# Will this change to a Trainium2 kernel pass its check?

The kernel runs 3 model parts in a row (stable3, qwenmoe, mobilellm) on the 8 cores of one Trainium2 chip. It is written with Tile and Bass and kept as a source tree under src/, which a build step joins into one file. The check builds it, runs it in the instruction-level simulator with the race detector on, and compares the outputs with a reference. The source before the change passes.

## The change

~~~diff
--- a/src/common/arena.py
+++ b/src/common/arena.py
@@ -15,7 +15,7 @@
     "silu4": ([128, 144], F32), "hid4": ([128, 3, 48], BF16), "y2": ([48, 144], BF16),
     "gotf": ([96, 4, 144], BF16), "gq": ([48, 1922], BF16), "mt_all": ([128, 8, 54], BF16), "ss_all": ([8, 48], F32), "h4a": ([128, 8, 48], BF16),
     "h4b": ([128, 48], BF16), "got4": ([96, 4, 144], BF16),
-    "out0": ([96, 2560], BF16), "out1": ([96, 1152], BF16), "out1b": ([96, 896], BF16), "out2": ([48, 1152], BF16),
+    "out0": ([96, 2048], BF16), "out0b": ([96, 512], BF16), "out1": ([96, 1152], BF16), "out1b": ([96, 896], BF16), "out2": ([48, 1152], BF16),
 }
 ZONES = {
     "low": {
--- a/src/common/exchange.py
+++ b/src/common/exchange.py
@@ -5,9 +5,9 @@
 from src.common.kit import CORES, F32
 from src.mobilellm.config import LOWER, UPPER
 LANDINGS = {
-    "y0 parts": ("got1",), "h2": ("ht2", "ss2_all"), "y1 parts": ("gotf",), "qkv parts": ("gq",), "row parts": ("got2", "got_o"), "mix": ("mt_all",),
-    "h4": ("h4a", "h4b"), "h4 sums": ("ss_all",), "rest parts": ("got2",), "rows": ("out0", "out1"), "mlp parts": ("got4",), "rest rows": ("out1b",),
-    "y2 rows": ("out2",),
+    "y0 parts": ("got1",), "h2": ("ht2", "ss2_all"), "y1 parts": ("gotf",), "qkv parts": ("gq",), "row parts": ("got2",), "mix": ("mt_all",),
+    "h4": ("h4a", "h4b"), "h4 sums": ("ss_all",), "rows": ("out0", "out1"), "rest parts": ("got2", "got_o"), "mlp parts": ("got4",),
+    "rest rows": ("out0b", "out1b"), "y2 rows": ("out2",),
 }
 class Exchange:
     def __init__(self, kit):
--- a/src/common/stream.py
+++ b/src/common/stream.py
@@ -39,8 +39,8 @@
             self.loads[i].after = max(self.loads[i].after, self.loads[i - 1].after)
     def issue(self, upto, hold=None):
         sync = self.kit.nc.sync
-        if hold:
-            hold[0].wait(sync, hold[1])
+        for line, count in hold or ():
+            line.wait(sync, count)
         last = self.loads.index(self.by_name[upto])
         while self.issued <= last:
             ld = self.loads[self.issued]
--- a/src/mobilellm/attend.py
+++ b/src/mobilellm/attend.py
@@ -28,7 +28,7 @@
         here, there = slice(64 * g, 64 * g + 64), slice(64 - 64 * g, 128 - 64 * g)
         out += deal(kit, [(*done, tiles[here, :, g:g + 2, :], cols[here, :, 0:3:2, :]), (*done, tiles[there, :, 2 * g, :], cols[here, :, 1, :])], name)
     return out
-def run(kit):
+def run(kit, upto):
     mem = kit.mem
     with section(kit, "mo_attend") as sec:
         halves, summed, v_folded = queries.add(kit)
@@ -38,5 +38,8 @@
         scored = softmax.scores(kit, ready)
         shown = softmax.turn(kit, *softmax.probabilities(kit, scored, scale))
         names = ("gq", "stat", "qk", "v_new", "qt", "turn", "sparse", "kt", "p", "pb", "pt", "dg", "pn", "mt", "gain2", "tab16", "tab32", "minus_half")
-        ends(sec, mix(kit, shown), *(mem[t] for t in names), *(mem.bank[b] for b in {*QK, V, SS, FLIP, ROT, SCORES, MIX, PN}))
+        mixed = mix(kit, shown)
+        kit.stream.issue(upto, hold=mixed)
+        kit.fill.ends(sec)
+        ends(sec, mixed, *(mem[t] for t in names), *(mem.bank[b] for b in {*QK, V, SS, FLIP, ROT, SCORES, MIX, PN}))
 
--- a/src/mobilellm/mlp.py
+++ b/src/mobilellm/mlp.py
@@ -7,7 +7,8 @@
 from src.common.rms import inv_root
 from src.common.warm import warm
 from src.mobilellm.config import D, HID, TILES
-GATE, UP, SUM, SCALE, DOWN = 0, 1, 2, 3, (4, 7)
+GATE, UP, SUM, DOWN = 0, 1, 2, (4, 7)
+SCALE = slice(64, 112)
 def scale(kit):
     nc, mem, st = kit.nc, kit.mem, kit.mem["stat"]
     pe, dve, pool = (kit.lines[n] for n in ("pe", "dve", "pool"))
@@ -27,12 +28,12 @@
         stream.free(mm, f"mo_{name}")
         if name == "gate":
             kit.lines["dve"].wait(nc.tensor, diag)
-            spread = kit.lines["pe"].inc(nc.tensor.matmul(mem.bank[SCALE][:, 0:48], lhsT=kit.c32["ones"][:48, :], rhs=mem["rdiag"][:],
+            spread = kit.lines["pe"].inc(nc.tensor.matmul(mem.bank[SUM][:, SCALE], lhsT=kit.c32["ones"][:48, :], rhs=mem["rdiag"][:],
                                                           start=True, stop=True))
     return spread
 def hidden(kit, spread):
     mem, act, dve, freed, stream = kit.mem, kit.lines["act"], kit.lines["dve"], kit.lines["freed"], kit.stream
-    [(_, at)] = deal(kit, [(kit.lines["pe"], spread, mem["r4"][:], mem.bank[SCALE][:, 0:48])])
+    [(_, at)] = deal(kit, [(kit.lines["pe"], spread, mem["r4"][:], mem.bank[SUM][:, SCALE])])
     r3 = mem["r4"][:].rearrange("p (o t) -> p o t", o=1).broadcast_to([128, HID, 48])
     scaled = [times(kit, mem[f"{name}4"][:].rearrange("p (m t) -> p m t", m=HID), mem.bank[b][:, 0:144].rearrange("p (m t) -> p m t", m=HID), r3,
                     (dve, at), (freed, stream.count_of(f"mo_{name}"))) for name, b in (("gate", GATE), ("up", UP))]
@@ -53,11 +54,10 @@
 def run(kit):
     mem = kit.mem
     with section(kit, "mo_mlp") as sec:
-        warm(kit, DOWN[0], 8)
         spread = sums(kit, scale(kit))
         hid = hidden(kit, spread)
         warm(kit, DOWN[0], 1)
         shown = store(kit, DOWN, down(kit, hid), mem["part4"])
         names = ("h4a", "h4b", "ss_all", "stat", "minus_half", "rdiag", "r4", "gate4", "up4", "silu4", "hid4", "part4", "gain2", "tab16", "tab32")
-        ends(sec, shown, *(mem[t] for t in names), *(mem.bank[b] for b in (GATE, UP, SUM, SCALE, *DOWN)))
+        ends(sec, shown, *(mem[t] for t in names), *(mem.bank[b] for b in (GATE, UP, SUM, *DOWN)))
 
--- a/src/mobilellm/out.py
+++ b/src/mobilellm/out.py
@@ -2,7 +2,7 @@
 from src.common.lines import section
 from src.mobilellm.config import ROWS_MINE, SEQ, TILES, both
 OUT, SUM = 3, 4
-def run(kit):
+def run(kit, upto):
     nc, mem, stream = kit.nc, kit.mem, kit.stream
     pe, act, dve, freed = (kit.lines[n] for n in ("pe", "act", "dve", "freed"))
     x2, pay, sq = mem["x2"], mem["pay"], mem["sq4"]
@@ -21,6 +21,7 @@
         paid = dve.inc(nc.vector.tensor_tensor(out=pay[:], in0=x2[:], in1=gain, op=ALU.mult))
         dve.wait(nc.scalar, added)
         squared = act.inc(nc.scalar.activation(out=sq[:], in_=x2[:], func=ACT.Square))
+        stream.issue(upto, hold=[(dve, paid)])
         act.wait(nc.tensor, squared)
         for i, (first, rows) in enumerate(ROWS_MINE):
             mm = nc.tensor.matmul(mem.bank[SUM][0:1, 0:48], lhsT=kit.c32["ones"][:rows, 0:1], rhs=sq[:rows, i, :], start=i == 0, stop=i == 1)
--- a/src/mobilellm/project.py
+++ b/src/mobilellm/project.py
@@ -45,13 +45,13 @@
     pq = mem["pq"]
     with section(kit, "mo_project") as sec:
         folded, scaled, squared = features(kit)
-        stream.issue(upto, hold=(kit.lines["pe"], folded))
         warm(kit, SPARE, 4)
         done, sums = products(kit, scaled, squared)
         jobs = [(*at, pq[:, 384 * c:384 * c + width], mem.bank[b][:112, 0:width]) for c, (at, b, width) in enumerate(zip(done, PROJECT, (384, 384, 192)))]
         shown = deal(kit, jobs[:2])
         shown += deal(kit, [(*sums, pq[:48, SUMS:SUMS + 2].bitcast(F32), mem.bank[SQ][:48, 0:1])], "act")
         shown += deal(kit, jobs[2:])
+        stream.issue(upto, hold=shown)
         ends(sec, shown, *(mem[t] for t in ("gotf", "xt", "xg", "sq3", "pq", "ga", "gain2", "tab16", "tab32")),
              *(mem.bank[b] for b in (*PROJECT, XT)))
 
--- a/src/mobilellm/queries.py
+++ b/src/mobilellm/queries.py
@@ -3,7 +3,6 @@
 from src.common.kit import ACT, ALU, F32
 from src.common.products import fold
 from src.common.rms import inv_root
-from src.common.warm import warm
 from src.mobilellm.config import FLIP, NEW, PQ_AT, QK, ROT, SCORES, SEQ, SS, SUMS, V
 def add(kit):
     nc, mem, pe = kit.nc, kit.mem, kit.lines["pe"]
@@ -31,12 +30,12 @@
         line.wait(nc.tensor, count)
     op, ps = flip(kit, FLIP, [qk[:, 128 * j:128 * j + 128] for j in range(3)], 128)
     flips = pe.inc(op)
-    warm(kit, ROT, 1)
+    kit.fill.take(1)
     [(_, flipped)] = deal(kit, [(pe, flips, mem["qt"][:], ps[:, 0:384].rearrange("p (j c b) -> p j c b", j=3, c=4)[:, :, :, 0:SEQ])])
     dve.wait(nc.tensor, flipped)
     turned = pe.inc(nc.tensor.matmul(mem.bank[ROT][:, 0:72], lhsT=mem["turn"][:], rhs=mem["qt"][:].rearrange("p j c b -> p (j c b)"),
                                      start=True, stop=True))
-    warm(kit, SCORES, 2)
+    kit.fill.take(2)
     rot = mem.bank[ROT][:, 0:72].rearrange("p (j c b) -> p j c b", j=3, c=4)
     shown = []
     for g, name in enumerate(("dve", "act")):
--- a/src/mobilellm/softmax.py
+++ b/src/mobilellm/softmax.py
@@ -13,7 +13,8 @@
             mm = nc.tensor.matmul(mem.bank[SCORES][32 * a:32 * a + 32, 0:KEYS], lhsT=mem["sparse"][:, first:first + 32], rhs=mem["kt"][:, i, 0:KEYS],
                                   start=r == 0, stop=i + BAND >= PAIRS or r == BAND - 1, skip_group_check=True, tile_position=(0, 32 * a))
     scored = kit.lines["pe"].inc(mm)
-    warm(kit, ROT, 5)
+    kit.fill.take(4)
+    warm(kit, ROT, 2)
     return scored
 def compact(ap):
     return ap.rearrange("p (a w) -> p a w", a=4)[:, :, 0:6 * BAND]
--- a/src/qwenmoe/down.py
+++ b/src/qwenmoe/down.py
@@ -1,7 +1,6 @@
-from src.common.evacuate import deal
 from src.common.halves import beside, blocks, spot
 from src.common.products import along
-from src.qwenmoe.config import A, B, DOWN_A, DOWN_B, EXPERTS, HID
+from src.qwenmoe.config import B, DOWN_A, DOWN_B, EXPERTS, HID
 def pieces(first, width):
     out, a = [], first
     while a < first + width:
@@ -37,28 +36,9 @@
             stream.free(mm, load)
     return done
 def seed(kit):
+    mm = None
     for bank, (first, width) in zip(DOWN_B, B):
         for at, n, src, wide in pieces(first, width):
-            along(kit, [kit.mem.bank[bank][:96, at:at + wide]], kit.mem["place"][:, n, :], [kit.mem["y0"][:, src:src + wide]], at == 0, False)
-def matmuls(kit, experts=range(EXPERTS)):
-    nc, mem, pe, stream = kit.nc, kit.mem, kit.lines["pe"], kit.stream
-    done = []
-    for e in experts:
-        load = f"qw_down_b{e}"
-        w = stream.wait(nc.tensor, load)
-        def some(m, which, stop=False):
-            outs = [mem.bank[DOWN_B[i]][:96, 0:B[i][1]] for i in which]
-            rows = [w[:HID[m], m, B[i][0] - A:B[i][0] - A + B[i][1]] for i in which]
-            return along(kit, outs, mem["hid2"][:HID[m], 3 * e + m, :], rows, False, stop)
-        if e < EXPERTS - 1:
-            mm = [some(m, range(len(B))) for m in range(3)][-1][-1]
-        else:
-            for i in range(len(B)):
-                mm = [some(m, [i], m == 2) for m in range(3)][-1][-1]
-                done += [(pe, pe.inc(mm))] if i < len(B) - 1 else [(kit.lines["freed"], stream.count_of(load))]
-        stream.free(mm, load)
-    return done
-def store(kit, done):
-    mem = kit.mem
-    return deal(kit, [(line, count, mem["part_b"][:, a - A:a - A + width], mem.bank[b][:96, 0:width]) for (line, count), (a, width), b in zip(done, B, DOWN_B)])
+            [mm] = along(kit, [kit.mem.bank[bank][:96, at:at + wide]], kit.mem["place"][:, n, :], [kit.mem["y0"][:, src:src + wide]], at == 0, False)
+    return mm
 
--- /dev/null
+++ b/src/qwenmoe/fill.py
@@ -0,0 +1,52 @@
+from src.common.evacuate import deal
+from src.common.products import along
+from src.qwenmoe import down
+from src.qwenmoe.config import A, B, DOWN_B, EXPERTS, HID
+from src.stable3 import rest as stable3_rest
+class Fill:
+    def __init__(self, kit):
+        self.kit, self.steps, self.done, self.shown, self.touched = kit, [], {}, None, {}
+        banks = [f"bank{b}" for b in DOWN_B]
+        self.steps.append((("place", "y0", *banks), None, lambda: down.seed(kit)))
+        for e in range(EXPERTS):
+            order = [(m, i) for i in range(len(B)) for m in range(3)] if e == EXPERTS - 1 else [(m, i) for m in range(3) for i in range(len(B))]
+            for n, (m, i) in enumerate(order):
+                self.steps.append((("hid2", banks[i]), f"qw_down_b{e}" if n == len(order) - 1 else None, lambda e=e, m=m, i=i: self.product(e, m, i)))
+        for i in range(8):
+            names = (f"bank{stable3_rest.BANK}", *(("hid1",) if i else ("x_all", "tab16")))
+            self.steps.append((names, "st_rest" if i == 7 else None, lambda i=i: stable3_rest.step(kit, i)))
+    def product(self, e, m, i):
+        kit, (first, width) = self.kit, B[i]
+        w = kit.stream.wait(kit.nc.tensor, f"qw_down_b{e}")
+        [mm] = along(kit, [kit.mem.bank[DOWN_B[i]][:96, 0:width]], kit.mem["hid2"][:HID[m], 3 * e + m, :],
+                     [w[:HID[m], m, first - A:first - A + width]], False, e == EXPERTS - 1 and m == 2)
+        if e == EXPERTS - 1 and m == 2 and i == 0:
+            self.done[0] = (kit.lines["pe"], kit.lines["pe"].inc(mm))
+        return mm
+    def take(self, count):
+        kit, names = self.kit, set()
+        for touched, freed, step in self.steps[:count]:
+            mm = step()
+            names |= {*touched}
+            if freed:
+                kit.stream.free(mm, freed)
+                done = {f"qw_down_b{EXPERTS - 1}": 1, "st_rest": 2}.get(freed)
+                self.done[done] = (kit.lines["freed"], kit.stream.count_of(freed))
+        steps, self.steps = self.steps[:count], self.steps[count:]
+        if steps:
+            self.shown = (kit.lines["freed"], kit.stream.count_of(freed)) if freed else (kit.lines["pe"], kit.lines["pe"].inc(mm))
+            self.touched |= dict.fromkeys(names, self.shown)
+    def store(self):
+        mem = self.kit.mem
+        jobs = [(*self.done[i], mem["part_b"][:, a - A:a - A + width], mem.bank[b][:96, 0:width]) for i, ((a, width), b) in enumerate(zip(B, DOWN_B))]
+        shown = deal(self.kit, jobs + [(*self.done[2], mem["part_o"][:], mem.bank[stable3_rest.BANK][:96, :])], "act dve")
+        for n, (line, count) in zip(("part_b", "part_b", "part_o"), shown):
+            self.touched[n, line] = (line, count)
+        for b, at in zip((*DOWN_B, stable3_rest.BANK), shown):
+            self.touched[f"bank{b}", at[0]] = at
+    def ends(self, sec):
+        for name, (line, count) in self.touched.items():
+            name = name[0] if isinstance(name, tuple) else name
+            sec.ends(line, count, self.kit.mem.bank[int(name[4:])] if name.startswith("bank") else self.kit.mem[name])
+        self.touched = {}
+
--- a/src/qwenmoe/layer.py
+++ b/src/qwenmoe/layer.py
@@ -1,9 +1,11 @@
 from src.common import halves
 from src.common.evacuate import ends
 from src.common.lines import section
+from src.common.warm import warm
 from src.qwenmoe import down, experts, scale
-from src.qwenmoe.config import DOWN_A, DOWN_B, EXPERTS
-def run(kit, upto):
+from src.qwenmoe.config import DOWN_A, EXPERTS
+FRESH = (0, 1, 2, 4)
+def run(kit, upto, then):
     nc, mem, lines = kit.nc, kit.mem, kit.lines
     with section(kit, "qwenmoe") as sec:
         for name in ("sparse", "kt"):
@@ -20,21 +22,11 @@
             read.append(done)
             hid.append(shown)
         first = halves.store(kit, DOWN_A[0], down.matmuls_a(kit, 0, hid[1:]), mem["part_a0"])
+        kit.stream.issue(then, hold=first)
         down.seed_a(kit, 1)
         shown = halves.store(kit, DOWN_A[1], down.matmuls_a(kit, 1, hid[1:]), mem["part_a1"])
+        warm(kit, FRESH, 4)
         ends(sec, first, mem["part_a0"], *(mem.bank[b] for b in DOWN_A[0]))
-        ends(sec, shown, *(mem[t] for t in ("ht2", "silu2", "tmp2", "hid2", "gates", "part_a1", "place", "y0", "tab32", "gs2", "ss2_all",
+        ends(sec, shown, *(mem[t] for t in ("ht2", "silu2", "tmp2", "hid2", "gates", "part_a1", "place", "y0", "gain2", "tab16", "tab32", "gs2", "ss2_all",
                                             "var2", "r2_own", "r2_cols", "minus_half")), *(mem.bank[b] for b in range(8) if b not in DOWN_A[0]))
-def rest(kit, some):
-    mem, freed = kit.mem, kit.lines["freed"]
-    with section(kit, f"qw_rest{some[0]}") as sec:
-        if 0 in some:
-            down.seed(kit)
-        done = down.matmuls(kit, some)
-        tensors = [mem["hid2"], *(mem.bank[b] for b in DOWN_B)] + [mem["place"], mem["y0"]] * (0 in some)
-        shown = [(freed, freed.total)]
-        if 3 in some:
-            shown = down.store(kit, done)
-            tensors.append(mem["part_b"])
-        ends(sec, shown, *tensors)
 
--- a/src/schedule.py
+++ b/src/schedule.py
@@ -4,7 +4,7 @@
 from src.common.exchange import Exchange, mine_pieces, row_pieces
 from src.common.halves import HALF, HIGH
 from src.common.kit import Kit
-from src.common.lines import Line
+from src.common.lines import Line, section
 from src.common.stream import Stream
 from src.mobilellm import attend, finish, keys, mlp, out, project
 from src.mobilellm import config as mobilellm_config
@@ -12,14 +12,16 @@
 from src.qwenmoe import config as qwenmoe_config
 from src.qwenmoe import head
 from src.qwenmoe import layer as qwenmoe
+from src.qwenmoe.fill import Fill
 from src.stable3 import config as stable3_config
 from src.stable3 import layer as stable3
 from src.stable3 import rest as stable3_rest
 def loads(ins):
     b = qwenmoe_config.loads_down(ins, "b")
     return (stable3_config.loads(ins) + qwenmoe_config.loads_in(ins) + qwenmoe_config.loads_down(ins, "a")
-            + stable3_rest.loads(ins) + mobilellm_config.loads_project(ins) + mobilellm_config.loads_past(ins, "k") + b[:1]
-            + mobilellm_config.loads_past(ins, "v") + b[1:3] + mobilellm_config.loads_out(ins) + b[3:] + mobilellm_config.loads_mlp(ins))
+            + mobilellm_config.loads_project(ins) + mobilellm_config.loads_past(ins, "k") + b[:1]
+            + mobilellm_config.loads_past(ins, "v") + b[1:3] + mobilellm_config.loads_out(ins) + b[3:]
+            + stable3_rest.loads(ins) + mobilellm_config.loads_mlp(ins))
 def run(tc, ins, outs):
     kit = Kit(tc, ins, outs)
     mem = kit.mem = Arena(kit.nc)
@@ -37,37 +39,43 @@
     vectors.spread(kit)
     head.run(kit)
     x.at("h2").slots_to_all(mem["ht2"], mem["h2t"], mem["ss2_all"], mem["ss2_row"])
-    qwenmoe.run(kit, "qw_down_b0")
+    qwenmoe.run(kit, "qw_down_a3", then="qw_down_b0")
     x.at("y1 parts").halves_to_owners(mem["gotf"], mem["part_a0"], hold=True)
-    stable3_rest.run(kit)
-    blocks = [(mem["got2"][48 * h:48 * h + 48, HALF * g:HALF * g + HALF], mem[f"part_a{h}"][HIGH * g:HIGH * g + 48]) for h in range(2) for g in range(2)]
-    x.at("row parts").rows_to_owners(*blocks, (mem["got_o"][:], mem["part_o"][:]))
 def third_layer(kit, mem, x):
     nc, outs = kit.nc, kit.outs
-    project.run(kit, "mo_down")
+    kit.fill = Fill(kit)
+    project.run(kit, "qw_down_b3")
     x.at("qkv parts").sequences_to_owners(mem["gq"], mem["pq"])
+    blocks = [(mem["got2"][48 * h:48 * h + 48, HALF * g:HALF * g + HALF], mem[f"part_a{h}"][HIGH * g:HIGH * g + 48]) for h in range(2) for g in range(2)]
+    x.at("row parts").rows_to_owners(*blocks)
     keys.run(kit)
-    qwenmoe.rest(kit, (0,))
-    attend.run(kit)
+    attend.run(kit, "mo_gate")
     x.at("mix").slots_to_all(mem["mt_all"], mem["mt"])
-    qwenmoe.rest(kit, (1, 2))
+    filled(kit, "mix", 12)
     outputs.rows(kit, "y1a", "got2", 0, 3, 384, 1)
-    outputs.rows(kit, "y0r", "got_o", 0, 1, 512, 7)
-    out.run(kit)
+    out.run(kit, "mo_down")
     x.at("h4").mine_to_all(mem["h4a"], mem["h4b"], mem["pay"])
     x.at("h4 sums").row_to_all(mem["ss_all"], mem["ss_row"])
-    qwenmoe.rest(kit, (3,))
+    x.at("rows").to_rank0(row_pieces(mem["out0"], mem["y0"], 4, 512) + row_pieces(mem["out1"], mem["y1a"], 3, 384))
+    filled(kit, "h4", 14, last=True)
+    x.at("rest parts").rows_to_owners((mem["got2"][:, 1152:2048], mem["part_b"][:]), (mem["got_o"][:], mem["part_o"][:]))
     mlp.run(kit)
-    x.at("rest parts").rows_to_owners((mem["got2"][:, 1152:2048], mem["part_b"][:]))
-    x.at("rows").to_rank0(row_pieces(mem["out0"], mem["y0"], 4, 512) + row_pieces(mem["out0"], mem["y0r"], 1, 512, 2048)
-                          + row_pieces(mem["out1"], mem["y1a"], 3, 384))
     x.at("mlp parts").halves_to_owners(mem["got4"], mem["part4"])
-    nc.sync.dma_start(out=outs[0][:, :], in_=mem["out0"][:])
+    nc.sync.dma_start(out=outs[0][:, 0:2048], in_=mem["out0"][:, 0:2048])
     nc.sync.dma_start(out=outs[1][:, 0:1152], in_=mem["out1"][:])
     outputs.rows(kit, "y1b", "got2", 1152, 2, 448, 6)
-    x.at("rest rows").to_rank0(row_pieces(mem["out1b"], mem["y1b"], 2, 448))
+    outputs.rows(kit, "y0r", "got_o", 0, 1, 512, 7)
+    x.at("rest rows").to_rank0(row_pieces(mem["out1b"], mem["y1b"], 2, 448) + row_pieces(mem["out0b"], mem["y0r"], 1, 512))
     finish.run(kit)
     x.at("y2 rows").to_rank0(mine_pieces(mem["out2"], mem["y2"], MINE))
+    nc.sync.dma_start(out=outs[0][:, 2048:], in_=mem["out0b"][:])
     nc.sync.dma_start(out=outs[1][:, 1152:], in_=mem["out1b"][:])
     nc.sync.dma_start(out=outs[2][:, :], in_=mem["out2"][:])
+def filled(kit, name, steps, last=False):
+    with section(kit, f"fill_{name}") as sec:
+        kit.fill.take(steps)
+        if last:
+            assert not kit.fill.steps
+            kit.fill.store()
+        kit.fill.ends(sec)
 
--- a/src/stable3/layer.py
+++ b/src/stable3/layer.py
@@ -16,7 +16,7 @@
         vectors.load(kit)
         std = norm.stats(kit)
         vectors.made(kit)
-        for name in ("out0", "out1", "out1b", "out2"):
+        for name in ("out0", "out0b", "out1", "out1b", "out2"):
             sec.ends(pool, pool.inc(nc.gpsimd.memset(mem[name][:], 0.0)), mem[name])
         vec = norm.gains(kit)
         ready = norm.features(kit, std, vec)
--- a/src/stable3/rest.py
+++ b/src/stable3/rest.py
@@ -1,25 +1,15 @@
-from src.common.evacuate import deal, ends
-from src.common.lines import section
 from src.common.products import along
 from src.common.stream import Load
-from src.common.warm import warm
 from src.stable3.config import HID, MAIN
 BANK = 3
-WARM = (0, 1, 2, 4)
 def loads(ins):
     wd = ins["stable3_w_down"]
     src = wd[0:768, MAIN:].rearrange("(k p) n -> p k n", p=128)
     return [Load("st_rest", [128, 7, 512], lambda t: [(t[:, 0:6, :], src), (t[:96, 6, :], wd[768:864, MAIN:])])]
-def run(kit):
-    nc, mem, freed, stream = kit.nc, kit.mem, kit.lines["freed"], kit.stream
-    with section(kit, "st_rest") as sec:
-        w = stream.wait(nc.tensor, "st_rest")
-        ps = mem.bank[BANK][:96, :]
-        along(kit, [ps], kit.c16["eighth"][:96, 0:96], [mem["x_all"][:, MAIN:]], True, False)
-        for i in range(7):
-            mms = along(kit, [ps], mem["hid1"][:HID[i], i, :], [w[:HID[i], i, :]], False, i == 6)
-        stream.free(mms[-1], "st_rest")
-        shown = deal(kit, [(freed, stream.count_of("st_rest"), mem["part_o"][:], ps)])
-        warm(kit, WARM, 9)
-        ends(sec, shown, mem["x_all"], mem["hid1"], mem["tab16"], mem["gain2"], mem["part_o"], *(mem.bank[b] for b in WARM), mem.bank[BANK])
+def step(kit, i):
+    mem, ps = kit.mem, kit.mem.bank[BANK][:96, :]
+    w = kit.stream.wait(kit.nc.tensor, "st_rest")
+    if i == 0:
+        return along(kit, [ps], kit.c16["eighth"][:96, 0:96], [mem["x_all"][:, MAIN:]], True, False)[0]
+    return along(kit, [ps], mem["hid1"][:HID[i - 1], i - 1, :], [w[:HID[i - 1], i - 1, :]], False, i == 7)[0]
 
~~~

## Review

The change moves expert-down and stable3-rest work into a Fill class, merges the mlp SCALE bank into SUM, and splits out0 into out0 and out0b. What do Line.wait, Line.inc and section.ends do?

~~~text
$ cat -n src/common/lines.py | sed -n '1,30p'
1	from contextlib import contextmanager
2	class Line:
3	    def __init__(self, tc, name):
4	        self.sem = tc.alloc_semaphore(name)
5	        self.name = name
6	        self.total = 0
7	        self.entry = 0
8	    def inc(self, inst, n=1):
9	        inst.then_inc(self.sem, n)
10	        self.total += n
11	        return self.total
12	    def wait(self, engine, count):
13	        engine.wait_ge(self.sem, max(0, count - self.entry))
14	class Section:
15	    def __init__(self):
16	        self.done = {}
17	    def ends(self, line, count, *tensors):
18	        self.done.setdefault((line.sem, count - line.entry), []).extend(t[:] for t in tensors)
19	@contextmanager
20	def section(kit, name):
21	    for line in kit.lines.values():
22	        line.entry = line.total
23	    kit.stream.begin()
24	    sec = Section()
25	    with kit.tc.tile_critical(name=name, done=sec.done):
26	        yield sec
27	        kit.stream.ends(sec)
28	        for line in kit.lines.values():
29	            if line.total > line.entry:
30	                sec.done.setdefault((line.sem, line.total - line.entry), [])
~~~

Lines.py 13 waits relative to section entry. Down.py supplies the shape of the products that fill.py copies. What does it hold before the change, line by line?

~~~text
$ cat -n src/qwenmoe/down.py | sed -n '1,63p'
1	from src.common.evacuate import deal
2	from src.common.halves import beside, blocks, spot
3	from src.common.products import along
4	from src.qwenmoe.config import A, B, DOWN_A, DOWN_B, EXPERTS, HID
5	def pieces(first, width):
6	    out, a = [], first
7	    while a < first + width:
8	        end = min(first + width, (a // 512 + 1) * 512)
9	        out.append((a - first, a // 512, a % 512, end - a))
10	        a = end
11	    return out
12	def seed_a(kit, half):
13	    mem, banks = kit.mem, DOWN_A[half]
14	    for b, g, first in blocks():
15	        for at, n, src, width in pieces(first, 288):
16	            beside(kit, spot(kit, banks, b, g, at, width), g, mem["place"][:, n, 48 * half:48 * half + 48], mem["y0"][:, src:src + width], at == 0, False)
17	def matmuls_a(kit, half, hid_ready):
18	    nc, mem, pe, stream = kit.nc, kit.mem, kit.lines["pe"], kit.stream
19	    done, last = [], half == 1
20	    for e in range(EXPERTS):
21	        load = f"qw_down_a{e}"
22	        w = stream.wait(nc.tensor, load)
23	        kit.lines["dve"].wait(nc.tensor, hid_ready[e])
24	        def some(m, which, stop=False):
25	            mm = None
26	            for b, g, first in which:
27	                mm = beside(kit, spot(kit, DOWN_A[half], b, g), g, mem["hid2"][:HID[m], 3 * e + m, 48 * half:48 * half + 48],
28	                            w[:HID[m], m, first:first + 288], False, stop)
29	            return mm
30	        if e < EXPERTS - 1:
31	            mm = [some(m, blocks()) for m in range(3)][-1]
32	        else:
33	            for b in range(2):
34	                mm = [some(m, blocks()[2 * b:2 * b + 2], m == 2) for m in range(3)][-1]
35	                done += [(kit.lines["freed"], stream.count_of(load))] if last and b else [(pe, pe.inc(mm))]
36	        if last:
37	            stream.free(mm, load)
38	    return done
39	def seed(kit):
40	    for bank, (first, width) in zip(DOWN_B, B):
41	        for at, n, src, wide in pieces(first, width):
42	            along(kit, [kit.mem.bank[bank][:96, at:at + wide]], kit.mem["place"][:, n, :], [kit.mem["y0"][:, src:src + wide]], at == 0, False)
43	def matmuls(kit, experts=range(EXPERTS)):
44	    nc, mem, pe, stream = kit.nc, kit.mem, kit.lines["pe"], kit.stream
45	    done = []
46	    for e in experts:
47	        load = f"qw_down_b{e}"
48	        w = stream.wait(nc.tensor, load)
49	        def some(m, which, stop=False):
50	            outs = [mem.bank[DOWN_B[i]][:96, 0:B[i][1]] for i in which]
51	            rows = [w[:HID[m], m, B[i][0] - A:B[i][0] - A + B[i][1]] for i in which]
52	            return along(kit, outs, mem["hid2"][:HID[m], 3 * e + m, :], rows, False, stop)
53	        if e < EXPERTS - 1:
54	            mm = [some(m, range(len(B))) for m in range(3)][-1][-1]
55	        else:
56	            for i in range(len(B)):
57	                mm = [some(m, [i], m == 2) for m in range(3)][-1][-1]
58	                done += [(pe, pe.inc(mm))] if i < len(B) - 1 else [(kit.lines["freed"], stream.count_of(load))]
59	        stream.free(mm, load)
60	    return done
61	def store(kit, done):
62	    mem = kit.mem
63	    return deal(kit, [(line, count, mem["part_b"][:, a - A:a - A + width], mem.bank[b][:96, 0:width]) for (line, count), (a, width), b in zip(done, B, DOWN_B)])
~~~

Which lines of src/qwenmoe/config.py set DOWN_A and DOWN_B?

~~~text
$ grep -rnE '^.*$' src/qwenmoe/config.py
1:from src.common.stream import Load
2:D, F = 2048, 352
3:EXPERTS = 4
4:J = 2
5:TILES = 16
6:CHUNKS = TILES // J
7:HID = [128, 128, 96]
8:FOLD, SUM, FLIP = (0, 1), 2, (3, 4)
9:SCALE = 7
10:GATE, UP = (0, 2), (1, 3)
11:HALVES = 2
12:STEP = CHUNKS // HALVES
13:A = 1152
14:B = [(1152, 448), (1600, 448)]
15:DOWN_A, DOWN_B = ((4, 5), (6, 7)), (5, 6)
16:def matrix(ins, name, e):
17:    return ins[f"qwenmoe_w_{name}"][e] if e < 3 else ins[f"qwenmoe_w_s{name[0]}"]
18:def loads_in(ins):
19:    out = []
20:    for e in range(EXPERTS):
21:        for name in ("gate", "up"):
22:            w = matrix(ins, name, e).rearrange("(c p j) n -> p c (j n)", p=128, j=J)
23:            for h in range(HALVES):
24:                src = w[:, STEP * h:STEP * h + STEP]
25:                out.append(Load(f"qw_{name}{e}{h}", [128, STEP, J * F], lambda t, src=src: [(t[:], src)]))
26:    return out
27:def loads_down(ins, part):
28:    first, end, cuts = {"a": (0, A, ((0, A),)), "b": (A, D, ((0, 512), (512, D - A)))}[part]
29:    out = []
30:    for e in range(EXPERTS):
31:        w = matrix(ins, "down", e)[:, first:end]
32:        main, tail = w[0:256].rearrange("(k p) n -> p k n", p=128), w[256:352]
33:        def pieces(t, main=main, tail=tail):
34:            return [(dst[..., a:b], src[..., a:b]) for a, b in cuts for dst, src in ((t[:, 0:2, :], main), (t[:96, 2, :], tail))]
35:        out.append(Load(f"qw_down_{part}{e}", [128, 3, end - first], pieces))
36:    return out
~~~

The config file gives banks 5 and 6 to DOWN_B. Hazard: SUM bank shared in mlp.py. What does mlp.py write to bank SUM?

~~~text
$ cat -n src/mobilellm/mlp.py | sed -n '1,62p'
1	from src.common.evacuate import deal, ends
2	from src.common.gated import silu, times
3	from src.common.halves import beside, blocks, spot, store
4	from src.common.kit import ALU
5	from src.common.lines import section
6	from src.common.products import Spot, across
7	from src.common.rms import inv_root
8	from src.common.warm import warm
9	from src.mobilellm.config import D, HID, TILES
10	GATE, UP, SUM, SCALE, DOWN = 0, 1, 2, 3, (4, 7)
11	def scale(kit):
12	    nc, mem, st = kit.nc, kit.mem, kit.mem["stat"]
13	    pe, dve, pool = (kit.lines[n] for n in ("pe", "dve", "pool"))
14	    total = pe.inc(nc.tensor.matmul(mem.bank[SUM][:48, 0:1], lhsT=mem["ss_all"][:], rhs=kit.c32["ones"][:8, 0:1], start=True, stop=True))
15	    pe.wait(nc.vector, total)
16	    rooted = inv_root(kit, st[:48, 51:52], mem.bank[SUM][:48, 0:1], st[:48, 50:51], D)
17	    pool.wait(nc.vector, rooted)
18	    return dve.inc(nc.vector.tensor_scalar(out=mem["rdiag"][:], in0=kit.c32["ident"][:48, 0:48], scalar1=st[:48, 51:52], scalar2=None, op0=ALU.mult))
19	def sums(kit, diag):
20	    nc, mem, stream = kit.nc, kit.mem, kit.stream
21	    for name, b in (("gate", GATE), ("up", UP)):
22	        w = stream.wait(nc.tensor, f"mo_{name}")
23	        for m in range(HID):
24	            for k in range(TILES):
25	                h = mem["h4a"][:, k, :] if k < 8 else mem["h4b"][:]
26	                mm = across(kit, [Spot(mem.bank[b], 128, 48 * m, 48)], [w[:, k, 128 * m:128 * m + 128]], h, k == 0, k == TILES - 1)
27	        stream.free(mm, f"mo_{name}")
28	        if name == "gate":
29	            kit.lines["dve"].wait(nc.tensor, diag)
30	            spread = kit.lines["pe"].inc(nc.tensor.matmul(mem.bank[SCALE][:, 0:48], lhsT=kit.c32["ones"][:48, :], rhs=mem["rdiag"][:],
31	                                                          start=True, stop=True))
32	    return spread
33	def hidden(kit, spread):
34	    mem, act, dve, freed, stream = kit.mem, kit.lines["act"], kit.lines["dve"], kit.lines["freed"], kit.stream
35	    [(_, at)] = deal(kit, [(kit.lines["pe"], spread, mem["r4"][:], mem.bank[SCALE][:, 0:48])])
36	    r3 = mem["r4"][:].rearrange("p (o t) -> p o t", o=1).broadcast_to([128, HID, 48])
37	    scaled = [times(kit, mem[f"{name}4"][:].rearrange("p (m t) -> p m t", m=HID), mem.bank[b][:, 0:144].rearrange("p (m t) -> p m t", m=HID), r3,
38	                    (dve, at), (freed, stream.count_of(f"mo_{name}"))) for name, b in (("gate", GATE), ("up", UP))]
39	    silued = silu(kit, mem["silu4"][:], mem["gate4"][:], dve, scaled[0])
40	    return times(kit, mem["hid4"][:].rearrange("p m t -> p (m t)"), mem["silu4"][:], mem["up4"][:], (act, silued), (dve, scaled[1]))
41	def down(kit, hid):
42	    nc, mem, pe, stream = kit.nc, kit.mem, kit.lines["pe"], kit.stream
43	    w = stream.wait(nc.tensor, "mo_down")
44	    kit.lines["dve"].wait(nc.tensor, hid)
45	    done = []
46	    for b in range(2):
47	        for m in range(HID):
48	            for _, g, first in blocks()[2 * b:2 * b + 2]:
49	                mm = beside(kit, spot(kit, DOWN, b, g), g, mem["hid4"][:, m, :], w[:, m, first:first + 288], m == 0, m == HID - 1)
50	        done.append((kit.lines["freed"], stream.count_of("mo_down")) if b else (pe, pe.inc(mm)))
51	    stream.free(mm, "mo_down")
52	    return done
53	def run(kit):
54	    mem = kit.mem
55	    with section(kit, "mo_mlp") as sec:
56	        warm(kit, DOWN[0], 8)
57	        spread = sums(kit, scale(kit))
58	        hid = hidden(kit, spread)
59	        warm(kit, DOWN[0], 1)
60	        shown = store(kit, DOWN, down(kit, hid), mem["part4"])
61	        names = ("h4a", "h4b", "ss_all", "stat", "minus_half", "rdiag", "r4", "gate4", "up4", "silu4", "hid4", "part4", "gain2", "tab16", "tab32")
62	        ends(sec, shown, *(mem[t] for t in names), *(mem.bank[b] for b in (GATE, UP, SUM, SCALE, *DOWN)))
~~~

Mlp.py 14 to 18 order the single SUM read by DVE before rdiag, and line 29 makes PE wait for rdiag, so the spread after it writes other columns of the bank once that read is done, subject to rms.py. New hazard: layer's FRESH holds bank 4 of DOWN_A[0]. Which banks and waits does warm use?

~~~text
$ grep -rnE '^.*$' src/common/warm.py
1:def warm(kit, banks, count):
2:    banks = (banks,) if isinstance(banks, int) else banks
3:    for i in range(count):
4:        kit.nc.tensor.matmul(kit.mem.bank[banks[i % len(banks)]][:], lhsT=kit.c16["ident"], rhs=kit.mem["gain2"][:], start=True, stop=True)
~~~

In the layer the store of half 0 reads banks 4 and 5 and yields first. What does layer.py hold before the change, and does PE wait for first anywhere?

~~~text
$ cat -n src/qwenmoe/layer.py | sed -n '1,39p'
1	from src.common import halves
2	from src.common.evacuate import ends
3	from src.common.lines import section
4	from src.qwenmoe import down, experts, scale
5	from src.qwenmoe.config import DOWN_A, DOWN_B, EXPERTS
6	def run(kit, upto):
7	    nc, mem, lines = kit.nc, kit.mem, kit.lines
8	    with section(kit, "qwenmoe") as sec:
9	        for name in ("sparse", "kt"):
10	            sec.ends(lines["pool"], lines["pool"].inc(nc.gpsimd.memset(mem[name][:], 0.0)), mem[name])
11	        kit.stream.issue(upto)
12	        down.seed_a(kit, 0)
13	        ready = scale.roots(kit)
14	        read, hid = [lines["dve"].entry] * 2, [lines["dve"].entry]
15	        for e in range(EXPERTS):
16	            experts.matmuls(kit, e, [] if e < 2 else [(lines["dve"], read[e])])
17	            if e == 0:
18	                scaled = scale.spread(kit, ready)
19	            done, shown = experts.hidden(kit, e, scaled, read[e], hid[e])
20	            read.append(done)
21	            hid.append(shown)
22	        first = halves.store(kit, DOWN_A[0], down.matmuls_a(kit, 0, hid[1:]), mem["part_a0"])
23	        down.seed_a(kit, 1)
24	        shown = halves.store(kit, DOWN_A[1], down.matmuls_a(kit, 1, hid[1:]), mem["part_a1"])
25	        ends(sec, first, mem["part_a0"], *(mem.bank[b] for b in DOWN_A[0]))
26	        ends(sec, shown, *(mem[t] for t in ("ht2", "silu2", "tmp2", "hid2", "gates", "part_a1", "place", "y0", "tab32", "gs2", "ss2_all",
27	                                            "var2", "r2_own", "r2_cols", "minus_half")), *(mem.bank[b] for b in range(8) if b not in DOWN_A[0]))
28	def rest(kit, some):
29	    mem, freed = kit.mem, kit.lines["freed"]
30	    with section(kit, f"qw_rest{some[0]}") as sec:
31	        if 0 in some:
32	            down.seed(kit)
33	        done = down.matmuls(kit, some)
34	        tensors = [mem["hid2"], *(mem.bank[b] for b in DOWN_B)] + [mem["place"], mem["y0"]] * (0 in some)
35	        shown = [(freed, freed.total)]
36	        if 3 in some:
37	            shown = down.store(kit, done)
38	            tensors.append(mem["part_b"])
39	        ends(sec, shown, *tensors)
~~~

halves.store decides which engine reads banks 4 and 5 and on which count. What do halves.py's lines say?

~~~text
$ grep -rnE '^.*$' src/common/halves.py
1:from src.common.evacuate import deal
2:HIGH = 64
3:WIDTH = 288
4:HALF = 2 * WIDTH
5:def blocks():
6:    return [(b, g, HALF * g + WIDTH * b) for b in range(2) for g in range(2)]
7:def spot(kit, banks, b, g, at=0, width=WIDTH):
8:    return kit.mem.bank[banks[b]][HIGH * g:HIGH * g + 48, at:at + width]
9:def beside(kit, out, g, hidden, columns, start, stop):
10:    return kit.nc.tensor.matmul(out, lhsT=hidden, rhs=columns, start=start, stop=stop, skip_group_check=True, tile_position=(0, HIGH * g))
11:def store(kit, banks, done, dst, order="dve act"):
12:    return deal(kit, [(*at, dst[:, WIDTH * b:WIDTH * b + WIDTH], kit.mem.bank[banks[b]][:112, 0:WIDTH]) for b, at in enumerate(done)], order)
13:def owners_piece(src, owner):
14:    g, n = divmod(owner, 4)
15:    return src[HIGH * g:HIGH * g + 48, 144 * n:144 * n + 144]
16:def landing(dst, sender):
17:    return dst[48 * (sender % 2):48 * (sender % 2) + 48, sender // 2, :]
~~~

Warm.py line 4 with FRESH and count 4 writes bank 4 at i=3, while halves.py 12 makes DVE, job 0, read bank 4 on PE's count, and layer.py 22 to 24 show no PE wait on first. Which docs lines define the race detector's ordering?

~~~text
$ grep -rnE '[Rr]ace.?(detect|cond)|happens.before|vector clock' docs
(library or docs, not printed)
~~~

The psum page, memories/02-psum.md near line 206, says accesses of two engines to one bank and quadrant must be ordered by semaphore whatever their bytes. What do the lines around it say about orders that count, in time or by waits?

~~~text
$ cat -n docs/trainium-docs/memories/02-psum.md | sed -n '180,222p'
(library or docs, not printed)
~~~

Whether Tile adds waits inside a critical section decides whether PE gets one on first. Which docs lines describe tile_critical and its done argument?

~~~text
$ grep -rnE tile_critical docs/trainium-docs/programming-models/02-tile.md
(library or docs, not printed)
~~~

The psum page says the detector raises PsumBankConflict when two engines use one bank and quadrant and nothing orders the two uses; the Tile page, line 118, says Tile puts no waits between the instructions of a critical section's body. Does experts.py make hid_ready a DVE count older than first, and which banks do experts read?

~~~text
$ cat -n src/qwenmoe/experts.py | sed -n '1,41p'
1	from src.common.gated import silu, times
2	from src.common.products import Spot, across
3	from src.qwenmoe.config import CHUNKS, F, GATE, HALVES, HID, J, STEP, UP
4	PARTS = ((128, 0, 192), (96, 192, 288))
5	def matmuls(kit, e, free):
6	    nc, mem, stream = kit.nc, kit.mem, kit.stream
7	    ht = mem["ht2"][:].rearrange("p r (k u t) -> p k u r t", k=16, u=2)
8	    for line, count in free:
9	        line.wait(nc.tensor, count)
10	    for name, bank in (("gate", GATE[e % 2]), ("up", UP[e % 2])):
11	        spots = [Spot(mem.bank[bank], rows, 96 * m) for m, rows in enumerate(HID)]
12	        for h in range(HALVES):
13	            load = f"qw_{name}{e}{h}"
14	            w = stream.wait(nc.tensor, load)
15	            for c in range(STEP * h, STEP * h + STEP):
16	                for j in range(J):
17	                    cols = [w[:, c % STEP, F * j + 128 * m:F * j + 128 * m + rows] for m, rows in enumerate(HID)]
18	                    mm = across(kit, spots, cols, ht[:, J * c + j], c == j == 0, c == CHUNKS - 1 and j == J - 1)
19	            stream.free(mm, load)
20	def hidden(kit, e, scaled, silu_read, tmp_read):
21	    nc, mem, stream = kit.nc, kit.mem, kit.stream
22	    act, dve, freed = kit.lines["act"], kit.lines["dve"], kit.lines["freed"]
23	    s, tmp, gs, r = mem["silu2"][:, e % 2, :], mem["tmp2"], mem["gs2"], mem["gates"]
24	    g, u = mem.bank[GATE[e % 2]], mem.bank[UP[e % 2]]
25	    hid = mem["hid2"][:, 3 * e:3 * e + 3, :].rearrange("p m t -> p (m t)")
26	    def times_rows(out, left, row, waits):
27	        for rows, a, b in PARTS:
28	            n = (b - a) // 96
29	            tiles = [t[:rows, a:b].rearrange("p (n t) -> p n t", n=n) for t in (out, left)]
30	            count = times(kit, *tiles, r[:rows, row:row + 1, :].broadcast_to([rows, n, 96]), *waits)
31	            waits = []
32	        return count
33	    scaled_g = times_rows(gs, g, 3, [(dve, scaled), (dve, tmp_read), (freed, stream.count_of(f"qw_gate{e}1"))])
34	    dve.wait(nc.scalar, silu_read)
35	    for rows, a, b in PARTS:
36	        silued = silu(kit, s[:rows, a:b], gs[:rows, a:b], dve, scaled_g)
37	    waits = [(act, silued), (freed, stream.count_of(f"qw_up{e}1"))]
38	    for rows, a, b in PARTS:
39	        read_u = times(kit, tmp[:rows, a:b], s[:rows, a:b], u[:rows, a:b], *waits)
40	        waits = []
41	    return read_u, times_rows(hid, tmp, e, [(dve, read_u)])
~~~

Experts.py line 41 gives hid as a DVE count taken before the half-0 store, and lines 24, 33 and 39 show reads of banks 0 to 3 that hid_ready covers. The order of reads in inv_root decides whether the SUM bank is free before the spread. What do the lines of rms.py say?

~~~text
$ grep -rnE '^.*$' src/common/rms.py
1:from src.common.kit import ALU
2:def inv_root(kit, out, total, scratch, width, eps=1e-6):
3:    nc, dve, pool = kit.nc, kit.lines["dve"], kit.lines["pool"]
4:    rows, cols = out.shape[0], out.shape[1]
5:    var = dve.inc(nc.vector.tensor_scalar(out=scratch, in0=total, scalar1=1.0 / width, scalar2=eps, op0=ALU.mult, op1=ALU.add))
6:    dve.wait(nc.gpsimd, var)
7:    return pool.inc(nc.gpsimd.tensor_tensor(out=out, in0=scratch, in1=kit.mem["minus_half"][:rows, 0:cols], op=ALU.pow))
~~~

Rms.py lines 5 to 7, with mlp.py 17, order the SUM read before rdiag. Nothing in those lines makes PE wait for first. Does the run report an unordered access on bank 4?

## Verdict

1. The change spreads qw_down_b and st_rest over Fill, reorders loads and exchanges, merges mlp's SCALE into SUM, splits out0, and moves a warm into qwenmoe/layer.py.
2. SUM: rms.py 5-7 and mlp.py 14-18 have DVE read the bank before rdiag, and PE waits on that count at mlp.py 29: closed.
3. Heaviest: layer.py's first store makes DVE copy bank 4 (halves.py 11-12, DOWN_A[0]=(4,5)). Before, the warm on bank 4 stood in the later st_rest section. Now warm(FRESH, 4) writes bank 4 at i=3 in the same section. Between first and the warm, PE waits only on loads and hid_ready, older DVE counts (down.py 22-23, experts.py 41); sync alone waits on first. Tile puts no waits between a body's instructions. The access is unordered, so PsumBankConflict.

Forecast: data race.

## The check

~~~text
tile_stack_stable3_qwenmoe_mobilellm.py: 40 modules, 1455 lines
E   concourse.bass_interp.WorkerRaceCondition: Worker process crashed during simulation: 1 (exit code 1), 2 (exit code 1), 3 (exit code 1), 4 (exit code 1), 5 (exit code 1), 6 (exit code 1), 7 (exit code 1), 8 (exit code 1)
E   Worker 1 raised bass_rust.PsumBankConflict: PSUM bank conflict (core 0): PE WRITE(bank4) and the earlier DVE READ(bank4) both use PSUM bank 4, partitions 0-31, and nothing orders them: the earlier instruction is DVE instruction #71 and engine PE is only synchronized with DVE instructions through #70. Two engines may not access one 2048-byte PSUM bank within the same 32-partition quadrant at the same time, reads included and whether or not their bytes overlap (here partitions 0-111 on DVE and 0-127 on PE): the bank is one single-ported RAM per partition and the hardware does not arbitrate. On trn2 the NEFF runs to completion and NRT reports TRAINIUM_NC_ERROR_TYPE_PSUM_COLLISION (NRT_EXEC_COMPLETED_WITH_ERR, code 1004), a colliding read can return corrupted data and a colliding Activation or DVE write is mostly dropped; measured for every pairing of a PE write, an Activation read or write and a DVE read or write in one block, clean across quadrants and across banks. Order the two with a semaphore wait, or put them on different banks. (neuron-cc's scheduler fences such pairs, in a p
E   Prior Instruction I-1437 : DVE TensorCopy wait:S[pe]>=20 out=[dt.bfloat16@timed_kernel/part_a0_173_set:[[576, 112], [1, 288]]] in=[dt.float32@bank4_set:[[512, 112], [1, 288]]]  update:S[dve]++1 layer=timed_kernel
E   Current Instruction I-1525 :  PE Matmult out=[dt.float32@bank4_set:[[512, 128], [1, 512]]] in=[dt.bfloat16@timed_kernel/gain2_98_set:[[512, 128], [1, 512]], dt.bfloat16@timed_kernel/tab16_95_set:[[1174, 128], [1, 128]]] start_tensor_calc=True stop_tensor_calc=True tile_size=(128, 128) tile_position=(0, 0)  layer=timed_kernel
E   Prior READ AP: PhysicalAccessPattern(ap=[[512, 112], [1, 288]], offset=0, dtype=dt.float32, dynamic_ap_info=None, memref='bank4', memsetref='bank4_set', shape_register=None, bass_ap=None)
E   Current WRITE AP: PhysicalAccessPattern(ap=[[512, 128], [1, 512]], offset=0, dtype=dt.float32, dynamic_ap_info=None, memref='bank4', memsetref='bank4_set', shape_register=None, bass_ap=None)
E   Prior Instruction Traceback:
E     File "test_sim_stack_stable3_qwenmoe_mobilellm.py", line 1161, in test_tile_stack_stable3_qwenmoe_mobilellm
E       _rtest()
E     File "test_sim_stack_stable3_qwenmoe_mobilellm.py", line 867, in test_tile_stack_stable3_qwenmoe_mobilellm
E       _ret = tile_stack_stable3_qwenmoe_mobilellm_kernel(tc, ins, outs)
E     File "src/main.py:6, in tile_stack_stable3_qwenmoe_mobilellm_kernel
E       schedule__run(tc, ins, outs)
E     File "src/schedule.py:33, in schedule__run
E       schedule__second_layer(kit, mem, x)
E     File "src/schedule.py:42, in schedule__second_layer
E       qwenmoe_layer__run(kit, "qw_down_a3", then="qw_down_b0")
E     File "src/qwenmoe/layer.py:24, in qwenmoe_layer__run
E       first = common_halves__store(kit, qwenmoe_config__DOWN_A[0], qwenmoe_down__matmuls_a(kit, 0, hid[1:]), mem["part_a0"])
E     File "src/common/halves.py:12, in common_halves__store
E       return common_evacuate__deal(kit, [(*at, dst[:, common_halves__WIDTH * b:common_halves__WIDTH * b + common_halves__WIDTH], kit.mem.bank[banks[b]][:112, 0:common_halves__WIDTH]) for b, at in enumerate(done)], order)
E     File "src/common/evacuate.py:9, in common_evacuate__deal
E       out.append((kit.lines[name], kit.lines[name].inc(copy(out=dst, in_=src))))
E   Current Instruction Traceback:
E     File "test_sim_stack_stable3_qwenmoe_mobilellm.py", line 1161, in test_tile_stack_stable3_qwenmoe_mobilellm
E       _rtest()
E     File "test_sim_stack_stable3_qwenmoe_mobilellm.py", line 867, in test_tile_stack_stable3_qwenmoe_mobilellm
E       _ret = tile_stack_stable3_qwenmoe_mobilellm_kernel(tc, ins, outs)
E     File "src/main.py:6, in tile_stack_stable3_qwenmoe_mobilellm_kernel
E       schedule__run(tc, ins, outs)
E     File "src/schedule.py:33, in schedule__run
E       schedule__second_layer(kit, mem, x)
E     File "src/schedule.py:42, in schedule__second_layer
E       qwenmoe_layer__run(kit, "qw_down_a3", then="qw_down_b0")
E     File "src/qwenmoe/layer.py:28, in qwenmoe_layer__run
E       common_warm__warm(kit, qwenmoe_layer__FRESH, 4)
E     File "src/common/warm.py:4, in common_warm__warm
E       kit.nc.tensor.matmul(kit.mem.bank[banks[i % len(banks)]][:], lhsT=kit.c16["ident"], rhs=kit.mem["gain2"][:], start=True, stop=True)
E   (The other workers' errors are in this exception's `raised`, and on stderr.)
1 failed
~~~

## Finding the cause

The run answered yes: PE's write of bank 4 at I-1525 and DVE's read at I-1437 have nothing ordering them, PE being synchronized with DVE through #70, one short of #71. Where do first, the second store and the warm stand in the changed layer.py?

~~~text
$ cat -n src/qwenmoe/layer.py | sed -n '1,32p'
1	from src.common import halves
2	from src.common.evacuate import ends
3	from src.common.lines import section
4	from src.common.warm import warm
5	from src.qwenmoe import down, experts, scale
6	from src.qwenmoe.config import DOWN_A, EXPERTS
7	FRESH = (0, 1, 2, 4)
8	def run(kit, upto, then):
9	    nc, mem, lines = kit.nc, kit.mem, kit.lines
10	    with section(kit, "qwenmoe") as sec:
11	        for name in ("sparse", "kt"):
12	            sec.ends(lines["pool"], lines["pool"].inc(nc.gpsimd.memset(mem[name][:], 0.0)), mem[name])
13	        kit.stream.issue(upto)
14	        down.seed_a(kit, 0)
15	        ready = scale.roots(kit)
16	        read, hid = [lines["dve"].entry] * 2, [lines["dve"].entry]
17	        for e in range(EXPERTS):
18	            experts.matmuls(kit, e, [] if e < 2 else [(lines["dve"], read[e])])
19	            if e == 0:
20	                scaled = scale.spread(kit, ready)
21	            done, shown = experts.hidden(kit, e, scaled, read[e], hid[e])
22	            read.append(done)
23	            hid.append(shown)
24	        first = halves.store(kit, DOWN_A[0], down.matmuls_a(kit, 0, hid[1:]), mem["part_a0"])
25	        kit.stream.issue(then, hold=first)
26	        down.seed_a(kit, 1)
27	        shown = halves.store(kit, DOWN_A[1], down.matmuls_a(kit, 1, hid[1:]), mem["part_a1"])
28	        warm(kit, FRESH, 4)
29	        ends(sec, first, mem["part_a0"], *(mem.bank[b] for b in DOWN_A[0]))
30	        ends(sec, shown, *(mem[t] for t in ("ht2", "silu2", "tmp2", "hid2", "gates", "part_a1", "place", "y0", "gain2", "tab16", "tab32", "gs2", "ss2_all",
31	                                            "var2", "r2_own", "r2_cols", "minus_half")), *(mem.bank[b] for b in range(8) if b not in DOWN_A[0]))
~~~

The project section is the next to use banks 0, 1, 2 and 4 after the warm. Does PE write them before another engine reads them?

~~~text
$ cat -n src/mobilellm/project.py | sed -n '1,57p'
1	from src.common.evacuate import deal, ends
2	from src.common.kit import ALU, F32
3	from src.common.lines import section
4	from src.common.products import along
5	from src.common.warm import warm
6	from src.mobilellm.config import D, PROJECT, ROWS_MINE, SPARE, SQ, SUMS, UPPER, XT, both
7	def features(kit):
8	    nc, mem, pe, dve = kit.nc, kit.mem, kit.lines["pe"], kit.lines["dve"]
9	    xt, xg, sq, sums = mem["xt"], mem["xg"], mem["sq3"], both(mem.bank[XT])
10	    for i, (first, rows) in enumerate(ROWS_MINE):
11	        for r in range(4):
12	            mm = nc.tensor.matmul(mem.bank[XT][:rows, 64 * i:64 * i + 48], lhsT=mem["gotf"][:, r, first:first + rows],
13	                                  rhs=kit.c16["twice48"][:96, :], start=r == 0, stop=r == 3)
14	    folded = pe.inc(mm)
15	    pe.wait(nc.vector, folded)
16	    gain = mem["ga"][:].rearrange("p (i o) -> p i o", o=1).broadcast_to([128, 2, 48])
17	    scaled = dve.inc(nc.vector.tensor_tensor(out=xg[:], in0=sums, in1=gain, op=ALU.mult))
18	    dve.wait(nc.vector, dve.inc(nc.vector.tensor_copy(out=xt[:], in_=sums)))
19	    return folded, scaled, dve.inc(nc.vector.tensor_tensor(out=sq[:], in0=xt[:], in1=xt[:], op=ALU.mult))
20	def products(kit, scaled, squared):
21	    nc, mem, pe, dve, stream = kit.nc, kit.mem, kit.lines["pe"], kit.lines["dve"], kit.stream
22	    w = stream.wait(nc.tensor, "mo_qkv")
23	    dve.wait(nc.tensor, scaled)
24	    done = []
25	    for c, b in enumerate(PROJECT):
26	        if c == 2:
27	            dve.wait(nc.tensor, squared)
28	            for i, (first, rows) in enumerate(ROWS_MINE):
29	                mms = along(kit, [mem.bank[SQ][:48, 0:1]], mem["sq3"][:rows, i, :], [kit.c32["ones"][:rows, 0:1]], i == 0, i == 1)
30	            summed = pe.inc(mms[-1])
31	        for i, (first, rows) in enumerate(ROWS_MINE):
32	            width = 384 if c < 2 else 192
33	            for g in range(2):
34	                at = 768 * c + width * g
35	                rhs = w[:rows, i, at:at + width]
36	                if at < D:
37	                    rhs = rhs.rearrange("p (g h e) -> p h g e", g=2, h=3)
38	                mm = nc.tensor.matmul(mem.bank[b][UPPER * g:UPPER * g + 48, 0:width], lhsT=mem["xg"][:rows, i, :], rhs=rhs, start=i == 0, stop=i == 1,
39	                                      skip_group_check=True, tile_position=(0, UPPER * g))
40	        done.append((pe, pe.inc(mm)) if c < 2 else (kit.lines["freed"], stream.count_of("mo_qkv")))
41	    stream.free(mm, "mo_qkv")
42	    return done, (pe, summed)
43	def run(kit, upto):
44	    mem, stream = kit.mem, kit.stream
45	    pq = mem["pq"]
46	    with section(kit, "mo_project") as sec:
47	        folded, scaled, squared = features(kit)
48	        warm(kit, SPARE, 4)
49	        done, sums = products(kit, scaled, squared)
50	        jobs = [(*at, pq[:, 384 * c:384 * c + width], mem.bank[b][:112, 0:width]) for c, (at, b, width) in enumerate(zip(done, PROJECT, (384, 384, 192)))]
51	        shown = deal(kit, jobs[:2])
52	        shown += deal(kit, [(*sums, pq[:48, SUMS:SUMS + 2].bitcast(F32), mem.bank[SQ][:48, 0:1])], "act")
53	        shown += deal(kit, jobs[2:])
54	        stream.issue(upto, hold=shown)
55	        ends(sec, shown, *(mem[t] for t in ("gotf", "xt", "xg", "sq3", "pq", "ga", "gain2", "tab16", "tab32")),
56	             *(mem.bank[b] for b in (*PROJECT, XT)))
~~~

scale.py in the qwenmoe layer uses bank SCALE, 7. Which engine reads it?

~~~text
$ cat -n src/qwenmoe/scale.py | sed -n '1,16p'
1	from src.common.evacuate import deal
2	from src.common.gated import times
3	from src.common.rms import inv_root
4	from src.qwenmoe.config import D, SCALE
5	def roots(kit):
6	    mem, pool = kit.mem, kit.lines["pool"]
7	    rooted = inv_root(kit, mem["r2_own"][:], mem["ss2_all"][:], mem["var2"][:], D)
8	    own = mem["r2_own"][:].rearrange("p (u o t) -> p u o t", u=2, o=1).broadcast_to([8, 2, 8, 6])
9	    spread = [t.rearrange("p (u r t) -> p u r t", u=2, r=8) for t in (mem["r2_cols"][:], kit.c32["own8"][:8, :])]
10	    return times(kit, *spread, own, (pool, rooted))
11	def spread(kit, ready):
12	    nc, mem, pe, dve = kit.nc, kit.mem, kit.lines["pe"], kit.lines["dve"]
13	    dve.wait(nc.tensor, ready)
14	    mm = nc.tensor.matmul(mem.bank[SCALE][:, 0:96], lhsT=kit.c32["ones"][:8, :], rhs=mem["r2_cols"][:], start=True, stop=True)
15	    [(_, shown)] = deal(kit, [(pe, pe.inc(mm), mem["gates"][:, 3, :], mem.bank[SCALE][:, 0:96])])
16	    return times(kit, mem["gates"][:, 0:3, :], mem["gates"][:, 0:3, :], mem["gates"][:, 3:4, :].broadcast_to([128, 3, 96]), (dve, shown))
~~~

Layer.py 24 to 28 put the warm after both stores with no PE wait on first, project.py 12 has PE write bank 4 next, and scale.py 14 writes bank 7, DVE by deal order copying it. The open question is whether a PE wait for the bank 4 store, first[0], before the warm lets the run pass.

The message names PE's Matmult I-1525 writing bank 4 and DVE's TensorCopy I-1437 reading it into part_a0, with PE synchronized with DVE through #70 while the copy is #71. The copy is the first job of halves.store at layer.py 24, on DOWN_A[0]=(4,5). The write is the fourth matmul of warm(kit, FRESH, 4) at layer.py 28, since FRESH[3] is 4. PE waits on hid_ready, counts older than that copy, and line 25 makes sync, not PE, wait for first. Before the change, a warm on bank 4 ran in the st_rest section, opened with done=, where Tile makes an instruction wait for earlier work on its tensors. The new line 28 moved the warm into the same body as the copy, and Tile puts no waits between a body's instructions.

~~~diff
--- a/src/qwenmoe/layer.py
+++ b/src/qwenmoe/layer.py
@@ -25,6 +25,8 @@
         kit.stream.issue(then, hold=first)
         down.seed_a(kit, 1)
         shown = halves.store(kit, DOWN_A[1], down.matmuls_a(kit, 1, hid[1:]), mem["part_a1"])
+        line, count = first[0]
+        line.wait(nc.tensor, count)
         warm(kit, FRESH, 4)
         ends(sec, first, mem["part_a0"], *(mem.bank[b] for b in DOWN_A[0]))
         ends(sec, shown, *(mem[t] for t in ("ht2", "silu2", "tmp2", "hid2", "gates", "part_a1", "place", "y0", "gain2", "tab16", "tab32", "gs2", "ss2_all",
~~~

PE will wait for DVE's copy of bank 4 before the warm, so the PsumBankConflict on bank 4 should go away. No cycle arises, since that copy waits only on a PE count reached earlier. The check likely passes, though the reordered exchanges were not proved.

~~~text
tile_stack_stable3_qwenmoe_mobilellm.py: 40 modules, 1457 lines
Relative error of output 0 in the simulator: 3.066e-03
Relative error of output 1 in the simulator: 4.715e-03
Relative error of output 2 in the simulator: 6.186e-03
1 passed
~~~

## Why

In the changed src/qwenmoe/layer.py, halves.store at line 24 makes DVE copy bank 4 into part_a0, and the fourth matmul of warm(kit, FRESH, 4) at line 28 makes PE write bank 4 in the same section. The sync queue waited on that copy's count at line 25, but PE did not: the PsumBankConflict shows PE synchronized with DVE through #70, while the copy is #71. The patch added just a PE wait on first[0] before the warm, and the check passed, so the two runs isolate the missing wait.

In this kernel, a PE warm on bank 4 after DVE's copy of it into part_a0 failed in the copy's own section without a PE wait on the copy's count, and held in the later st_rest section before the change, or in the copy's own section with that wait.

Read before the verdict: src/common/lines.py:1-30, src/qwenmoe/down.py:1-63, src/mobilellm/mlp.py:1-62, src/qwenmoe/layer.py:1-39, docs/trainium-docs/memories/02-psum.md:180-222, src/qwenmoe/experts.py:1-41.
